# Will this change to a Trainium2 kernel pass its check?

The kernel runs 3 model parts in a row (fnetb, mingru, cerebras) on the 8 cores of one Trainium2 chip. It is written with Tile and Bass and kept as a source tree under src/, which a build step joins into one file. The check builds it, runs it in the instruction-level simulator with the race detector on, and compares the outputs with a reference. The source before the change passes.

## The change

~~~diff
--- a/src/cerebras/dense.py
+++ b/src/cerebras/dense.py
@@ -4,7 +4,7 @@
 from src.cerebras.config import UP_BIAS
 GELU = mybir.ActivationFunctionType.Gelu_apprx_tanh
 def up(core, ready):
-    c, mem, counts = core, core.mem, []
+    c, mem = core, core.mem
     w = [c.stream.use(f"cu{k}") for k in range(6)]
     waits(c.PE, ready)
     for n in range(3):
@@ -18,34 +18,27 @@
         for f in (0, 1):
             i = 2 * n + f
             ins = c.ACT.activation(mem["hidden3"][:, i, :], bank[:, 128 * f : 128 * f + 128], GELU, bias=c.columns.col(UP_BIAS, i), scale=1.0)
-        counts.append(c.act.by(ins))
+        wait(c.POOL, c.act, c.act.by(ins))
         ring.done(c, 4 + n, c.act)
+        mine, theirs = mem["hidden3"][:, 2 * n : 2 * n + 2, :].rearrange("p a t -> p (a t)"), mem[f"all_hidden{n}"]
+        c.links.gather(c.links.hidden[n], theirs[:], mine, settle=n == 2)
+        c.holds(c.pool, mem["hidden3"], theirs)
     c.stream.free(*(f"cu{k}" for k in range(6)))
     c.holds(c.pe, mem["h2_t"], *c.bank[4:7])
     c.holds(c.act, mem["hidden3"], mem["cols"])
-    return counts
-def down(core, counts):
-    c, mem = core, core.mem
+def down(core):
+    c, mem, out = core, core.mem, core.bank[0][:, 0:192]
     w = [c.stream.use(f"cd{k}") for k in range(6)]
-    mm = lambda q, f: c.PE.matmul(
-        c.bank[q][:, 0:384], lhsT=mem["hidden3"][:, f, :], rhs=w[f][:, 384 * q : 384 * q + 384], start=f == 0, stop=f == 5, skip_group_check=True
-    )
-    for f in range(4):
-        wait(c.PE, c.act, counts[f // 2])
-        for q in range(4):
-            mm(q, f)
-    wait(c.PE, c.act, counts[2])
-    for q in (2, 3, 1, 0):
-        mm(q, 4)
-        v = c.pe.by(mm(q, 5))
-        eng, tick = ((c.ACT, c.act), (c.DVE, c.dve))[q % 2]
-        wait(eng, c.pe, v)
-        out = mem["partial"][:, 384 * q : 384 * q + 384]
-        v = tick.by(eng.tensor_copy(out, c.bank[q][:, 0:384]) if q % 2 else eng.copy(out, c.bank[q][:, 0:384]))
-        c.holds(tick, mem["partial"], c.bank[q])
-        wait(c.POOL, tick, v)
-        c.links.scatter(c.links.parts, (2 * q, 2 * q + 1), mem["parts"], lambda s: mem["partial"][:, 192 * s : 192 * s + 192])
+    wait(c.PE, *c.late.now)
+    c.PE.matmul(out, lhsT=mem["ones"][:], rhs=mem["end_bias"][:], start=True, stop=False)
+    for n in range(3):
+        wait(c.PE, *c.links.hidden[n].now)
+        for r in range(8):
+            for f in (0, 1):
+                chunk, lhsT = 6 * r + 2 * n + f, mem[f"all_hidden{n}"][:, r, 128 * f : 128 * f + 128]
+                ins = c.PE.matmul(out, lhsT=lhsT, rhs=w[chunk // 8][:, chunk % 8, :], start=False, stop=n == 2 and r == 7 and f == 1)
+    v = c.pe.by(ins)
     c.stream.free(*(f"cd{k}" for k in range(6)))
-    c.links.parts.arrives(96)
-    c.holds(c.pe, mem["hidden3"], *c.bank[0:4])
+    c.holds(c.pe, *c.names("ones", "end_bias", "all_hidden0", "all_hidden1", "all_hidden2"), c.bank[0])
+    return v
 
--- a/src/cerebras/finish.py
+++ b/src/cerebras/finish.py
@@ -1,18 +1,12 @@
 from concourse import mybir
 from src.common.tick import wait
 A = mybir.AluOpType
-def finish(core):
-    c, mem, out = core, core.mem, core.bank[4][:, 0:192]
-    wait(c.PE, *c.late.now)
-    c.PE.matmul(out, lhsT=mem["ones"][:], rhs=mem["end_bias"][:], start=True, stop=False)
-    wait(c.PE, *c.links.parts.now)
-    for r in range(8):
-        ins = c.PE.matmul(out, lhsT=mem["ident"][:], rhs=mem["parts"][:, r, :], start=False, stop=r == 7)
-    wait(c.DVE, c.pe, c.pe.by(ins))
-    v = c.dve.by(c.DVE.tensor_tensor(mem["y_own"][:], out, mem["x_own"][:], op=A.add))
+def finish(core, summed):
+    c, mem = core, core.mem
+    wait(c.DVE, c.pe, summed)
+    v = c.dve.by(c.DVE.tensor_tensor(mem["y_own"][:], c.bank[0][:, 0:192], mem["x_own"][:], op=A.add))
     wait(c.POOL, c.dve, v)
     c.links.to_root(2, lambda r: mem["all_y"][:, r, :], mem["y_own"][:])
-    c.holds(c.pe, *c.names("parts", "ident", "ones", "end_bias"), c.bank[4])
-    c.holds(c.dve, *c.names("x_own", "y_own"), c.bank[4])
-    c.holds(c.pool, *c.names("partial", "y_own", "all_y"))
+    c.holds(c.dve, *c.names("x_own", "y_own"), c.bank[0])
+    c.holds(c.pool, *c.names("y_own", "all_y"))
 
--- a/src/cerebras/plan.py
+++ b/src/cerebras/plan.py
@@ -4,15 +4,15 @@
     "parity": ("const", 6624, (128, 192), BF),
     "flipped_keys": ("keys", 0, (128, 192, 128), BF), "values": ("values", 0, (128, 96, 256), BF),
     "row_in": ("act", 16896, (64, 768), BF), "rows_in": ("act", 23040, (64, 768), BF), "stat_in": ("act", 39584, (64, 8), F32),
-    "raw_in": ("act", 39616, (64, 12), F32), "all_mix": ("act", 25728, (128, 8, 192), BF), "parts": ("act", 25728, (128, 8, 192), BF),
-    "all_x": ("act", 6144, (128, 8, 102), F32), "x_sent": ("act", 29600, (128, 102), F32), "h_t": ("act", 3072, (128, 12, 64), BF), "q_t": ("act", 4608, (128, 192), BF),
+    "raw_in": ("act", 39616, (64, 12), F32), "all_mix": ("act", 25728, (128, 8, 192), BF),
+    "all_x": ("act", 18432, (128, 8, 102), F32), "x_sent": ("act", 29600, (128, 102), F32), "h_t": ("act", 3072, (128, 12, 64), BF), "q_t": ("act", 4608, (128, 192), BF),
     "k_t": ("act", 4992, (128, 192), BF), "qk": ("act", 5376, (128, 192), F32), "new_v": ("act", 24576, (64, 384), BF),
     "spread": ("act", 25344, (64, 3, 64), BF), "scores": ("act", 0, (128, 192), F32), "weights": ("act", 768, (64, 384), F32),
     "twice": ("act", 23040, (64, 3, 2, 128), BF), "weights_t": ("act", 37728, (128, 2, 192), BF), "mix_t": ("act", 38496, (128, 192), BF),
     "x_own": ("act", 28800, (128, 192), F32), "end_bias": ("act", 30368, (1, 192), BF),
     "x_slice": ("act", 30752, (128, 192), BF), "peak": ("act", 31136, (64, 16), F32), "y_own": ("act", 31200, (128, 192), BF),
     "wide_rows": ("act", 31584, (128, 1536), BF), "h2_t": ("act", 0, (128, 12, 128), BF), "hidden3": ("act", 3072, (128, 6, 128), BF),
-    "partial": ("act", 34656, (128, 1536), BF), "all_y": ("act", 0, (128, 8, 192), BF),
+    **{f"all_hidden{n}": ("act", 6144 + 4096 * n, (128, 8, 256), BF) for n in range(3)}, "all_y": ("act", 0, (128, 8, 192), BF),
 }
 def two_by_two(source):
     return source.rearrange("b h s e -> (b h s e)").rearrange("(q p x) -> p q x", p=128, x=256)
@@ -27,7 +27,7 @@
     return [(f"c{n}{k}", fours(f"cerebras_w_{n}")[k], (128, 4, 384), 2) for n in "qkv" for k in range(3)]
 def dense(ins):
     up = ins["cerebras_w_up"].rearrange("(k c p) d -> k p c d", p=128, c=2)
-    down = ins["cerebras_w_down"].rearrange("(k p) d -> k p d", p=128)
+    down = ins["cerebras_w_down"].rearrange("(k c p) d -> k p c d", p=128, c=8)
     rows = [("co", ins["cerebras_w_o"].rearrange("(c p) d -> p c d", p=128), (128, 12, 192), 3)]
-    return rows + [(f"cu{k}", up[k], (128, 2, 768), 2) for k in range(6)] + [(f"cd{k}", down[k], (128, 1536), 2) for k in range(6)]
+    return rows + [(f"cu{k}", up[k], (128, 2, 768), 2) for k in range(6)] + [(f"cd{k}", down[k], (128, 8, 192), 2) for k in range(6)]
 
--- a/src/common/exchange.py
+++ b/src/common/exchange.py
@@ -13,7 +13,8 @@
         self.core = core
         self.sent, self.lent, self.cast, self.read = (tick(n) for n in ("sent", "lent", "cast", "read"))
         self.pair, self.shared = ([tick(f"{n}{e}") for e in range(4)] for n in ("pair", "shared"))
-        self.ends, self.mix, self.x, self.parts = (tick(n) for n in ("ends_in", "mix_in", "x_in", "parts_in"))
+        self.ends, self.mix, self.x = (tick(n) for n in ("ends_in", "mix_in", "x_in"))
+        self.hidden = [tick(f"hidden_in{n}") for n in range(3)]
         self.rows, self.slices = tick("rows_in"), tick("slices_in")
         self.hello = tick("hello")
         self.root = [tick(f"root{i}") for i in range(3)]
@@ -25,30 +26,25 @@
         arrived.arrives(16)
         read.arrives(16)
         return c.pool.by(c.POOL.nop())
-    def gather(self, arrived, theirs, mine):
-        self.broadcast(arrived, theirs, mine, repeat="R p f -> S p R f")
-    def broadcast(self, arrived, theirs, mine, **pattern):
+    def gather(self, arrived, theirs, mine, settle=True):
         c, G = self.core, self.core.POOL
-        G.remote_dma_broadcast_einops(theirs, mine, arrived.sem, self.cast.sem, **pattern)
+        G.remote_dma_broadcast_einops(theirs, mine, arrived.sem, self.cast.sem, repeat="R p f -> S p R f")
         self.cast.arrives(G.remote_dma_broadcast_local_sem_inc)
         arrived.arrives(16)
-        wait(G, *self.cast.now)
+        if settle:
+            wait(G, *self.cast.now)
         c.pool.by(G.nop())
-    def arms(self, send, landed=None, settle=True):
+    def arms(self, send, landed):
         c, after = self.core, dict(self.reads)
         for arm in c.POOL.switch_core_id(n=ARMS):
             rank = arm.logical % 8
             sent = send(arm, rank)
             after[rank] = self.reads[rank] + sent
-            if sent and settle:
+            if sent:
                 c.POOL.wait_ge(self.read.sem, after[rank])
-            if landed:
-                landed(rank)
+            landed(rank)
         self.reads = after
         return c.pool.by(c.POOL.nop())
-    def scatter(self, arrived, ranks, theirs, mine):
-        send = lambda arm, rank: sum(self.transfer(arm, s, arrived, theirs[:, rank], mine(s)) for s in ranks)
-        return self.arms(send, settle=False)
     def transfer(self, arm, rank, arrived, theirs, mine):
         to = route(arm, rank)
         self.core.POOL.remote_dma(theirs, mine, arrived.sem, self.read.sem, **to)
--- a/src/main.py
+++ b/src/main.py
@@ -11,7 +11,7 @@
         "cerebras_w_q": (None, GROUP), "cerebras_w_k": (None, GROUP), "cerebras_w_v": (None, GROUP), "cerebras_b_q": (GROUP,),
         "cerebras_b_k": (GROUP,), "cerebras_b_v": (GROUP,), "cerebras_k_past": (PAIR, GROUP, None, None),
         "cerebras_v_past": (PAIR, GROUP, None, None), "cerebras_w_o": (None, ALL), "cerebras_b_o": (ALL,),
-        "cerebras_w_up": (None, ALL), "cerebras_b_up": (ALL,), "cerebras_w_down": (ALL, None), "cerebras_b_down": (ALL,),
+        "cerebras_w_up": (None, ALL), "cerebras_b_up": (ALL,), "cerebras_w_down": (None, ALL), "cerebras_b_down": (ALL,),
     }
 def tile_stack_fnetb_mingru_cerebras_kernel(tc, ins, outs):
     run(tc, ins, outs)
--- a/src/schedule.py
+++ b/src/schedule.py
@@ -154,6 +154,6 @@
     c.holds(c.pool, gathers[1])
     c.stream.pump()
     warm(c, 90)
-    dense.down(c, dense.up(c, widen.flip(c, widen.normalize(c))))
-    last.finish(c)
+    dense.up(c, widen.flip(c, widen.normalize(c)))
+    last.finish(c, dense.down(c))
 
~~~

## Review

The diff moves all_x to byte 18432 of "act", adds all_hidden0 to all_hidden2 from 6144 with 4096 bytes each, and drops parts and partial. Which tiles of src/cerebras/plan.py share those bytes, and how are the weight tiles declared?

~~~text
$ cat -n src/cerebras/plan.py | sed -n '1,40p'
1	from src.common.arena import BF, F32
2	TENSORS = {
3	    "v_bias": ("const", 5440, (1, 384), BF), "o_bias": ("const", 6208, (1, 192), BF), "ones32": ("const", 6592, (128, 1), F32),
4	    "parity": ("const", 6624, (128, 192), BF),
5	    "flipped_keys": ("keys", 0, (128, 192, 128), BF), "values": ("values", 0, (128, 96, 256), BF),
6	    "row_in": ("act", 16896, (64, 768), BF), "rows_in": ("act", 23040, (64, 768), BF), "stat_in": ("act", 39584, (64, 8), F32),
7	    "raw_in": ("act", 39616, (64, 12), F32), "all_mix": ("act", 25728, (128, 8, 192), BF), "parts": ("act", 25728, (128, 8, 192), BF),
8	    "all_x": ("act", 6144, (128, 8, 102), F32), "x_sent": ("act", 29600, (128, 102), F32), "h_t": ("act", 3072, (128, 12, 64), BF), "q_t": ("act", 4608, (128, 192), BF),
9	    "k_t": ("act", 4992, (128, 192), BF), "qk": ("act", 5376, (128, 192), F32), "new_v": ("act", 24576, (64, 384), BF),
10	    "spread": ("act", 25344, (64, 3, 64), BF), "scores": ("act", 0, (128, 192), F32), "weights": ("act", 768, (64, 384), F32),
11	    "twice": ("act", 23040, (64, 3, 2, 128), BF), "weights_t": ("act", 37728, (128, 2, 192), BF), "mix_t": ("act", 38496, (128, 192), BF),
12	    "x_own": ("act", 28800, (128, 192), F32), "end_bias": ("act", 30368, (1, 192), BF),
13	    "x_slice": ("act", 30752, (128, 192), BF), "peak": ("act", 31136, (64, 16), F32), "y_own": ("act", 31200, (128, 192), BF),
14	    "wide_rows": ("act", 31584, (128, 1536), BF), "h2_t": ("act", 0, (128, 12, 128), BF), "hidden3": ("act", 3072, (128, 6, 128), BF),
15	    "partial": ("act", 34656, (128, 1536), BF), "all_y": ("act", 0, (128, 8, 192), BF),
16	}
17	def two_by_two(source):
18	    return source.rearrange("b h s e -> (b h s e)").rearrange("(q p x) -> p q x", p=128, x=256)
19	def keys(ins, first, last):
20	    source = two_by_two(ins["cerebras_k_past"])
21	    return [(f"key{i}", source[:, 6 * i : 6 * i + 6, :], (128, 6, 256), 2) for i in range(first, last)]
22	def values(ins, tensor, first, last, key):
23	    source = two_by_two(ins["cerebras_v_past"])
24	    return [(f"value{i}", source[:, 6 * i : 6 * i + 6, :], tensor, tensor[:, 6 * i : 6 * i + 6, :], key) for i in range(first, last)]
25	def heads(ins):
26	    fours = lambda name: ins[name].rearrange("(k c p) d -> k p c d", p=128, c=4)
27	    return [(f"c{n}{k}", fours(f"cerebras_w_{n}")[k], (128, 4, 384), 2) for n in "qkv" for k in range(3)]
28	def dense(ins):
29	    up = ins["cerebras_w_up"].rearrange("(k c p) d -> k p c d", p=128, c=2)
30	    down = ins["cerebras_w_down"].rearrange("(k p) d -> k p d", p=128)
31	    rows = [("co", ins["cerebras_w_o"].rearrange("(c p) d -> p c d", p=128), (128, 12, 192), 3)]
32	    return rows + [(f"cu{k}", up[k], (128, 2, 768), 2) for k in range(6)] + [(f"cd{k}", down[k], (128, 1536), 2) for k in range(6)]
~~~

In plan.py, all_hidden0 to all_hidden2 cover act bytes 6144 to 18432, row_in covers 16896 to 18432, and all_x now covers 18432 to 21696. Which other files place tiles in "act", and who names all_x, row_in and the arena's regions?

~~~text
$ grep -rnE '"act"|all_x|row_in|x_sent|stat_in|TENSORS|all_hidden|\barena\b' src
src/schedule.py:6:from src.common.arena import BF
src/schedule.py:122:    v = c.links.fan_out(c.links.rows, c.mem["row_in"][:], lambda r: keep[64 * (r % 2) : 64 * (r % 2) + 64, :])
src/schedule.py:125:    c.holds(c.pool, *c.names("keep", "row_in", "x_slice"))
src/common/arena.py:3:REGION = {"const": (0, 7168), "keys": (7168, 49152), "values": (56320, 49152), "ring": (105472, 67584), "act": (173056, 39744)}
src/common/arena.py:8:        nc.alloc_sbuf_tensor("arena", [128, END], mybir.dt.uint8)
src/common/core.py:1:from src.common.arena import Arena
src/common/core.py:11:        self.pe, self.act, self.dve, self.pool = (Tick(tc, n) for n in ("pe", "act", "dve", "pool"))
src/common/stream.py:1:from src.common.arena import REGION
src/common/shared.py:1:from src.common.arena import BF, F32
src/common/shared.py:3:    "xt0": ("act", 0, (128, 2, 6, 128), BF), "xt1": ("act", 3072, (128, 2, 6, 128), BF), "hidden": ("act", 6144, (128, 12, 256), BF),
src/common/shared.py:4:    "send": ("act", 12288, (128, 768), BF), "rows": ("act", 13824, (128, 768), BF), "keep": ("act", 15360, (128, 768), BF),
src/common/shared.py:5:    **{f"recv{e}": ("act", 16896 + 1536 * e, (128, 768), BF) for e in range(4)},
src/common/shared.py:6:    "stat": ("act", 39424, (128, 8), F32), "raw": ("act", 39456, (128, 12), F32), "spare": ("act", 39520, (128, 8), F32),
src/common/shared.py:7:    "square_sums": ("act", 39552, (128, 2), F32),
src/common/consts.py:2:from src.common.arena import BF, F32
src/common/columns.py:2:from src.common.arena import BF, F32
src/fnetb/plan.py:1:from src.common.arena import BF, F32
src/fnetb/plan.py:3:TENSORS = {
src/fnetb/plan.py:7:    "wide": ("values", LATER + 9216, (128, 768), F32), "gain_row": ("act", 23040, (1, 768), BF), "bias_row": ("act", 24576, (1, 768), BF),
src/plan.py:9:    for table in (consts.PLAN, columns.PLAN, shared.PLAN, fnetb.TENSORS, mingru.TENSORS, cerebras.TENSORS):
src/mingru/plan.py:1:from src.common.arena import BF, F32
src/mingru/plan.py:3:TENSORS = {
src/mingru/plan.py:9:    "carry": ("values", LATER + 23264, (128, 2, 6), F32), "step_t": ("act", 35680, (12, 128), F32), "steps_t": ("act", 31584, (12, 8, 128), F32), "opened": ("act", 3072, (128, 2, 512), BF),
src/cerebras/intake.py:6:    c, x = core, core.mem["row_in"]
src/cerebras/widen.py:2:from src.common.arena import BF
src/cerebras/widen.py:7:    c, mem, x, rows = core, core.mem, core.mem["all_x"], core.mem["wide_rows"]
src/cerebras/plan.py:1:from src.common.arena import BF, F32
src/cerebras/plan.py:2:TENSORS = {
src/cerebras/plan.py:6:    "row_in": ("act", 16896, (64, 768), BF), "rows_in": ("act", 23040, (64, 768), BF), "stat_in": ("act", 39584, (64, 8), F32),
src/cerebras/plan.py:7:    "raw_in": ("act", 39616, (64, 12), F32), "all_mix": ("act", 25728, (128, 8, 192), BF), "parts": ("act", 25728, (128, 8, 192), BF),
src/cerebras/plan.py:8:    "all_x": ("act", 6144, (128, 8, 102), F32), "x_sent": ("act", 29600, (128, 102), F32), "h_t": ("act", 3072, (128, 12, 64), BF), "q_t": ("act", 4608, (128, 192), BF),
src/cerebras/plan.py:9:    "k_t": ("act", 4992, (128, 192), BF), "qk": ("act", 5376, (128, 192), F32), "new_v": ("act", 24576, (64, 384), BF),
src/cerebras/plan.py:10:    "spread": ("act", 25344, (64, 3, 64), BF), "scores": ("act", 0, (128, 192), F32), "weights": ("act", 768, (64, 384), F32),
src/cerebras/plan.py:11:    "twice": ("act", 23040, (64, 3, 2, 128), BF), "weights_t": ("act", 37728, (128, 2, 192), BF), "mix_t": ("act", 38496, (128, 192), BF),
src/cerebras/plan.py:12:    "x_own": ("act", 28800, (128, 192), F32), "end_bias": ("act", 30368, (1, 192), BF),
src/cerebras/plan.py:13:    "x_slice": ("act", 30752, (128, 192), BF), "peak": ("act", 31136, (64, 16), F32), "y_own": ("act", 31200, (128, 192), BF),
src/cerebras/plan.py:14:    "wide_rows": ("act", 31584, (128, 1536), BF), "h2_t": ("act", 0, (128, 12, 128), BF), "hidden3": ("act", 3072, (128, 6, 128), BF),
src/cerebras/plan.py:15:    "partial": ("act", 34656, (128, 1536), BF), "all_y": ("act", 0, (128, 8, 192), BF),
src/cerebras/out.py:1:from src.common.arena import BF
src/cerebras/out.py:19:    c, mem, x = core, core.mem, core.mem["x_sent"]
(43 lines in all)
~~~

The grep pointed to src/common/shared.py lines 3 to 5: hidden, send, rows, keep and recv0 to recv3 fill act bytes 6144 to 23040. src/schedule.py line 122 fans out keep. In which order does schedule.py use these tiles, and what stands before dense.up?

~~~text
$ cat -n src/schedule.py | sed -n '84,159p'
84	    c.links.to_root(0, lambda r: gather[128 * r : 128 * r + 128, :], mem["keep"][:])
85	    c.holds(c.pool, mem["keep"], gather)
86	    c.holds(c.dve, mem["keep"])
87	    c.holds(c.act, mem["keep"])
88	    preload.preload(c, F.Sigmoid)
89	    waits(c.PE, ready[0])
90	    begun = sides.begin(c, mem["xt1"])
91	    waits(c.PE, ready[1])
92	    joined = carry.join(c, gates.forget_and_feed(c, mem["xt1"], lambda f: None))
93	    sided = sides.end(c, mem["xt1"], begun)
94	    carry.exchange(c, joined)
95	    c.stream.pump()
96	    prepared = trail.prepare(c, sided)
97	    c.keys.flip("aaaaaaaaaaaa")
98	    counts = trail.trail(c, carry.combine(c, carry.receive(c)), prepared)
99	    warm(c, 10)
100	    c.stream.pump()
101	    product = lambda s: out.product(c, s, "go", 6, lambda f: (c.dve, counts[s, f]), "out_bias")
102	    sums.send(c, 2, product(1))
103	    product(0)
104	def gated_part(c):
105	    mem = c.mem
106	    c.keys.flip("aaaaaa")
107	    summed = sums.receive(c, 2)
108	    c.stream.pump()
109	    ready = turn_over(c, 2, summed, mingru.EPS, False, mem["xt0"], mingru.MLP_GAIN, keep=mem["keep"], flips="aaaa", idle=12)
110	    counts = gated.up(c, mem["xt0"], ready)
111	    c.stream.pump()
112	    product = lambda s: out.product(c, s, "md", 8, lambda f: (c.dve, counts[f // 2, s]))
113	    sums.send(c, 3, product(1))
114	    product(0)
115	def hand_over(c):
116	    summed = sums.receive(c, 3)
117	    a, d = sums.copy(c, 0, c.mem["keep"], [n for _, n in summed])
118	    wait(c.POOL, c.act, a)
119	    wait(c.POOL, c.dve, d)
120	    keep = c.mem["keep"]
121	    c.stream.pump()
122	    v = c.links.fan_out(c.links.rows, c.mem["row_in"][:], lambda r: keep[64 * (r % 2) : 64 * (r % 2) + 64, :])
123	    c.marks["rows"] = (c.pool, v)
124	    c.sliced = c.links.fan_out(c.links.slices, c.mem["x_slice"][:], lambda r: keep[:, 192 * (r % 4) : 192 * (r % 4) + 192])
125	    c.holds(c.pool, *c.names("keep", "row_in", "x_slice"))
126	    return v
127	def attention(c, arrived, gather):
128	    mem = c.mem
129	    prepare.build(c)
130	    c.links.to_root(1, lambda r: gather[128 * r : 128 * r + 128, :], mem["keep"][:])
131	    c.holds(c.pool, mem["keep"])
132	    c.stream.pump()
133	    while c.keys.n < BANKS:
134	        c.keys.flip("ad"[c.keys.n % 2])
135	        c.stream.pump()
136	    normalized = intake.normalize(c, arrived)
137	    warm(c, 24)
138	    ready = intake.flip(c, normalized)
139	    warm(c, 12)
140	    q, k = heads.query_and_key(c, ready)
141	    v = heads.value(c)
142	    preload.preload(c, F.Exp)
143	    multiplied = scores.multiply(c, q, k)
144	    scored = scores.cached(c, c.keys, q)
145	    new = scores.new(c, multiplied)
146	    c.stream.pump()
147	    d, a, spread = weights.rows(c, scored, new)
148	    mix.new(c, spread, v)
149	    mixed = mix.cached(c, weights.columns(c, d, a))
150	    preload.preload(c, F.Gelu_apprx_tanh)
151	    mix.exchange(c, mixed)
152	def dense_part(c, gathers):
153	    output.exchange(c, output.project(c))
154	    c.holds(c.pool, gathers[1])
155	    c.stream.pump()
156	    warm(c, 90)
157	    dense.down(c, dense.up(c, widen.flip(c, widen.normalize(c))))
158	    last.finish(c)
~~~

schedule.py lines 115 to 158 show keep leaving at 122, 124 and 130, and output.exchange at 153 before widen and dense.up at 157. From the grep hit at src/cerebras/out.py line 19: what does each core wait for before its broadcast into all_x?

~~~text
$ cat -n src/cerebras/out.py | sed -n '1,40p'
1	from src.common.arena import BF
2	from src.common.tick import wait
3	def project(core):
4	    c, mem, out = core, core.mem, core.bank[0][:, 0:192]
5	    w = c.stream.use("co")
6	    wait(c.PE, c.pool, c.sliced)
7	    c.PE.matmul(out, lhsT=mem["ident"][:], rhs=mem["x_slice"][:], start=True, stop=False)
8	    c.PE.matmul(out, lhsT=mem["ones"][:], rhs=mem["o_bias"][:], start=False, stop=False)
9	    wait(c.PE, *c.links.mix.now)
10	    for head in range(12):
11	        g, i = divmod(head, 3)
12	        lhsT = mem["all_mix"][:, 2 * g : 2 * g + 2, :].rearrange("p r (b h) -> p h (r b)", h=3)[:, i]
13	        ins = c.PE.matmul(out, lhsT=lhsT, rhs=w[:, head, :], start=False, stop=head == 11)
14	    v = c.pe.by(ins)
15	    c.stream.free("co")
16	    c.holds(c.pe, *c.names("ident", "x_slice", "ones", "o_bias", "all_mix"), c.bank[0])
17	    return v
18	def exchange(core, summed):
19	    c, mem, x = core, core.mem, core.mem["x_sent"]
20	    out = c.bank[0][:, 0:192]
21	    wait(c.DVE, c.pe, summed)
22	    c.DVE.tensor_copy(x[:, 0:96].bitcast(BF), out)
23	    v = c.dve.by(c.DVE.bn_stats(x[:, 96:102], out))
24	    c.dve.by(c.DVE.tensor_copy(mem["x_own"][:], out))
25	    wait(c.POOL, c.dve, v)
26	    c.links.gather(c.links.x, mem["all_x"][:], x[:])
27	    c.holds(c.dve, x, mem["x_own"], c.bank[0])
28	    c.holds(c.pool, x, mem["all_x"])
~~~

The grep pointed to src/cerebras/widen.py line 7, which names all_x and wide_rows. Which engines read all_x and write h2_t, what do they wait for, and which holds name these tiles after the receive and flip?

~~~text
$ cat -n src/cerebras/widen.py | sed -n '1,45p'
1	from src.common import norm
2	from src.common.arena import BF
3	from src.common.flip import gained
4	from src.common.tick import wait
5	from src.cerebras.config import EPS, MLP_BIAS, MLP_GAIN
6	def normalize(core):
7	    c, mem, x, rows = core, core.mem, core.mem["all_x"], core.mem["wide_rows"]
8	    for eng in (c.DVE, c.ACT):
9	        wait(eng, *c.links.x.now)
10	    v = norm.aggregate(c, x[:, :, 96:102], EPS, True)
11	    wait(c.ACT, c.dve, v)
12	    wait(c.DVE, c.dve, v)
13	    ready = [None] * 4
14	    for i in (0, 1):
15	        for j, scale, tick in ((2 + i, norm.on_act, c.act), (i, norm.on_dve, c.dve)):
16	            to = rows[:, 384 * j : 384 * j + 384].rearrange("p (r d) -> p r d", r=2)
17	            ready[j] = (tick, scale(c, to, x[:, 2 * j : 2 * j + 2, 0:96].bitcast(BF), True))
18	    for tick in (c.dve, c.act):
19	        c.holds(tick, x, rows, mem["stat"])
20	    return ready
21	def flip(core, ready):
22	    c, mem, flipped = core, core.mem, {}
23	    for j in (0, 2, 1, 3):
24	        wait(c.PE, *ready[j])
25	        for i in range(3):
26	            at = 384 * j + 128 * i
27	            ins = c.PE.matmul(c.bank[j][:, 128 * i : 128 * i + 128], lhsT=mem["wide_rows"][:, at : at + 128], rhs=mem["ident"][:], start=True, stop=True)
28	        flipped[j] = c.pe.by(ins)
29	    for j in range(4):
30	        eng, tick = (c.ACT, c.act) if j >= 2 else (c.DVE, c.dve)
31	        wait(eng, c.pe, flipped[j])
32	        for i in range(3):
33	            k = 3 * j + i
34	            ins = gained(c, j >= 2, mem["h2_t"][:, k, :], c.bank[j][:, 128 * i : 128 * i + 128], c.columns.col(MLP_GAIN, k), c.columns.col(MLP_BIAS, k))
35	        tick.by(ins)
36	        c.holds(tick, mem["h2_t"], mem["cols"], c.bank[j])
37	    c.holds(c.pe, *c.names("wide_rows", "ident"), *c.bank[0:4])
38	    return [c.dve.now, c.act.now]
~~~

out.py 21 to 26 show the broadcast into all_x after project; widen.py 8 to 9 and 36 to 38 show readers waiting for links.x and the DVE and ACT counts returned. From c.links.gather in the diff: which waits end each send, so that send, keep and hidden3 are no longer read by a transfer?

~~~text
$ cat -n src/common/exchange.py | sed -n '1,80p'
1	from concourse.libnrt import PhysicalAddress
2	from concourse.replica_groups import get_dma_mask_from_physical, logical_to_physical_core_id
3	from src.common.tick import Tick, wait
4	ARMS = 128
5	def route(arm, rank):
6	    there = PhysicalAddress.from_phys(logical_to_physical_core_id(arm.logical - arm.logical % 8 + rank))
7	    return dict(pid=there.pnc, routing_id=there.rid, dma_engine_mask=get_dma_mask_from_physical(arm.pa.phys, there.phys))
8	def engines(to):
9	    return bin(to["dma_engine_mask"]).count("1")
10	class Links:
11	    def __init__(self, core):
12	        tick = lambda name: Tick(core.tc, name, fresh=True)
13	        self.core = core
14	        self.sent, self.lent, self.cast, self.read = (tick(n) for n in ("sent", "lent", "cast", "read"))
15	        self.pair, self.shared = ([tick(f"{n}{e}") for e in range(4)] for n in ("pair", "shared"))
16	        self.ends, self.mix, self.x, self.parts = (tick(n) for n in ("ends_in", "mix_in", "x_in", "parts_in"))
17	        self.rows, self.slices = tick("rows_in"), tick("slices_in")
18	        self.hello = tick("hello")
19	        self.root = [tick(f"root{i}") for i in range(3)]
20	        self.reads = dict.fromkeys(range(8), 0)
21	    def to_pair(self, arrived, read, theirs, mine):
22	        c = self.core
23	        for arm in c.POOL.switch_core_id(n=ARMS):
24	            c.POOL.remote_dma(theirs, mine, arrived.sem, read.sem, **route(arm, arm.logical % 8 ^ 1))
25	        arrived.arrives(16)
26	        read.arrives(16)
27	        return c.pool.by(c.POOL.nop())
28	    def gather(self, arrived, theirs, mine):
29	        self.broadcast(arrived, theirs, mine, repeat="R p f -> S p R f")
30	    def broadcast(self, arrived, theirs, mine, **pattern):
31	        c, G = self.core, self.core.POOL
32	        G.remote_dma_broadcast_einops(theirs, mine, arrived.sem, self.cast.sem, **pattern)
33	        self.cast.arrives(G.remote_dma_broadcast_local_sem_inc)
34	        arrived.arrives(16)
35	        wait(G, *self.cast.now)
36	        c.pool.by(G.nop())
37	    def arms(self, send, landed=None, settle=True):
38	        c, after = self.core, dict(self.reads)
39	        for arm in c.POOL.switch_core_id(n=ARMS):
40	            rank = arm.logical % 8
41	            sent = send(arm, rank)
42	            after[rank] = self.reads[rank] + sent
43	            if sent and settle:
44	                c.POOL.wait_ge(self.read.sem, after[rank])
45	            if landed:
46	                landed(rank)
47	        self.reads = after
48	        return c.pool.by(c.POOL.nop())
49	    def scatter(self, arrived, ranks, theirs, mine):
50	        send = lambda arm, rank: sum(self.transfer(arm, s, arrived, theirs[:, rank], mine(s)) for s in ranks)
51	        return self.arms(send, settle=False)
52	    def transfer(self, arm, rank, arrived, theirs, mine):
53	        to = route(arm, rank)
54	        self.core.POOL.remote_dma(theirs, mine, arrived.sem, self.read.sem, **to)
55	        return engines(to)
56	    def fan_out(self, arrived, theirs, mine):
57	        G, transfer = self.core.POOL, self.transfer
58	        send = lambda arm, rank: sum(transfer(arm, r, arrived, theirs, mine(r)) for r in range(8)) if rank == 0 else 0
59	        return self.arms(send, lambda rank: G.wait_ge(arrived.sem, 16 if rank < 4 else 8))
60	    def to_root(self, i, theirs, mine):
61	        G, arrived = self.core.POOL, self.root[i]
62	        send = lambda arm, rank: self.transfer(arm, 0, arrived, theirs(rank), mine)
63	        return self.arms(send, lambda rank: G.wait_ge(arrived.sem, 96) if rank == 0 else None)
64	    def greet(self):
65	        c, t = self.core, self.core.mem["hello"]
66	        v = c.dve.by(c.DVE.memset(t[:, 0:8], 0.0))
67	        wait(c.POOL, c.dve, v)
68	        send = lambda arm, rank: self.transfer(arm, rank ^ 1, self.hello, t[:, 8:16], t[:, 0:8])
69	        self.arms(send, lambda rank: c.POOL.wait_ge(self.hello.sem, 16))
70	        c.holds(c.dve, t)
71	        c.holds(c.pool, t)
~~~

exchange.py lines 35 and 44 wait for sends in gather and arms; to_pair at 21 to 27 returns with no wait. Send at act 12288 goes under all_hidden0 or all_hidden1: who calls to_pair with send or recv tiles, and where are sent and lent waited for?

~~~text
$ grep -rnE 'to_pair|\.sent\b|\.lent\b|links\.(pair|shared|cast|read)\b|"send"|"recv|recv\{|"rows"\]|def (holds|names)|late\b|parts\b' src
src/schedule.py:123:    c.marks["rows"] = (c.pool, v)
src/common/sums.py:22:    c, out, into = core, core.mem["send"], core.mem[f"recv{e}"]
src/common/sums.py:24:        wait(eng, *c.links.sent.now)
src/common/sums.py:28:    c.links.to_pair(c.links.pair[e], c.links.sent, into[:], out[:])
src/common/sums.py:31:    c, counts, came = core, [], core.mem[f"recv{e}"]
src/common/sums.py:32:    wait(c.PE, *c.links.pair[e].now)
src/common/sums.py:42:    c.links.to_pair(c.links.shared[e], c.links.lent, xt[:, 1], xt[:, 0])
src/common/sums.py:44:    return [ready, [c.links.shared[e].now]]
src/common/flip.py:12:    c, rows, ident = core, core.mem["rows"], core.mem["ident"]
src/common/flip.py:24:        wait(eng, *c.links.lent.now)
src/common/core.py:12:        self.first, self.small, self.late = (Tick(tc, n) for n in ("first", "small", "late"))
src/common/core.py:20:        self.listed = [self.pe, self.act, self.dve, self.pool, self.first, self.small, self.late, *self.cached]
src/common/core.py:22:        self.together = [self.first, self.small, self.late, *self.table]
src/common/core.py:30:    def holds(self, tick, *tensors):
src/common/core.py:33:    def names(self, *names):
src/common/shared.py:4:    "send": ("act", 12288, (128, 768), BF), "rows": ("act", 13824, (128, 768), BF), "keep": ("act", 15360, (128, 768), BF),
src/common/shared.py:5:    **{f"recv{e}": ("act", 16896 + 1536 * e, (128, 768), BF) for e in range(4)},
src/common/consts.py:22:    core.late.by(core.SP.dma_start(out=core.mem[name][:], in_=row(core, vector)), 16)
src/common/consts.py:23:    core.holds(core.late, core.mem[name])
src/common/exchange.py:14:        self.sent, self.lent, self.cast, self.read = (tick(n) for n in ("sent", "lent", "cast", "read"))
src/common/exchange.py:16:        self.ends, self.mix, self.x, self.parts = (tick(n) for n in ("ends_in", "mix_in", "x_in", "parts_in"))
src/common/exchange.py:21:    def to_pair(self, arrived, read, theirs, mine):
src/fnetb/down.py:15:            wait(c.PE, *c.late.now)
src/fnetb/tables.py:21:    wait(c.PE, *c.late.now)
src/fnetb/finish.py:27:        ins = c.ACT.activation(mem["rows"][:, at], mem["keep"][:, at], SQUARE, scale=768**-0.5, accum_out=total[:, h : h + 1])
src/mingru/out.py:11:            terms.append((mem["ones"][:], lambda h: mem[bias][:, 384 * h : 384 * h + 384], c.late.now))
src/cerebras/mix.py:24:    waits(c.POOL, [c.links.sent.now, c.links.lent.now])
src/cerebras/plan.py:7:    "raw_in": ("act", 39616, (64, 12), F32), "all_mix": ("act", 25728, (128, 8, 192), BF), "parts": ("act", 25728, (128, 8, 192), BF),
src/cerebras/dense.py:47:        c.links.scatter(c.links.parts, (2 * q, 2 * q + 1), mem["parts"], lambda s: mem["partial"][:, 192 * s : 192 * s + 192])
src/cerebras/dense.py:49:    c.links.parts.arrives(96)
src/cerebras/finish.py:6:    wait(c.PE, *c.late.now)
src/cerebras/finish.py:8:    wait(c.PE, *c.links.parts.now)
src/cerebras/finish.py:10:        ins = c.PE.matmul(out, lhsT=mem["ident"][:], rhs=mem["parts"][:, r, :], start=False, stop=r == 7)
src/cerebras/finish.py:15:    c.holds(c.pe, *c.names("parts", "ident", "ones", "end_bias"), c.bank[4])
src/cerebras/heads.py:34:    wait(c.PE, *c.late.now)
~~~

src/cerebras/mix.py line 24 makes POOL wait for sent and lent, so the send at 12288 is over before any mix leaves. The diff leaves two hidden broadcasts unsettled, each 256 columns of BF wide. Where does the library define the broadcast, and which limits or queue rules does it state?

~~~text
$ grep -rnE 'remote_dma_broadcast|outstanding|in.flight|MAX_REMOTE|broadcast_local_sem|local_sem_inc' lib/concourse
(library or docs, not printed)
~~~

The grep pointed to lib/concourse/bass.py lines 811 to 870 for the broadcast; none of its shown lines stated a limit on pending sends. Which rules on width and pending sends does that definition state, measured against three sends of a 128 by 256 source?

~~~text
$ cat -n lib/concourse/bass.py | sed -n '800,872p'
(library or docs, not printed)
~~~

bass.py 811 to 846 only forwards to Rust and states no limit on width or pending sends, so that question stays open. From the grep hits at src/common/core.py lines 12 to 33: what do holds and names do, and does a list of ticks need the new hidden ticks?

~~~text
$ cat -n src/common/core.py | sed -n '1,70p'
1	from src.common.arena import Arena
2	from src.common.columns import Columns
3	from src.common.exchange import Links
4	from src.common.stream import Stream
5	from src.common.tick import Tick
6	class Core:
7	    def __init__(self, tc, ins, outs):
8	        self.tc, self.nc, self.ins, self.outs = tc, tc.nc, ins, outs
9	        nc = tc.nc
10	        self.PE, self.ACT, self.DVE, self.POOL, self.SP = nc.tensor, nc.scalar, nc.vector, nc.gpsimd, nc.sync
11	        self.pe, self.act, self.dve, self.pool = (Tick(tc, n) for n in ("pe", "act", "dve", "pool"))
12	        self.first, self.small, self.late = (Tick(tc, n) for n in ("first", "small", "late"))
13	        self.cached = [Tick(tc, f"cached{i}") for i in range(6)]
14	        self.table = [Tick(tc, f"table{i}") for i in range(5)]
15	        self.mem = Arena(nc)
16	        self.bank = self.mem.banks
17	        self.columns = Columns(self)
18	        self.stream = Stream(self)
19	        self.links = Links(self)
20	        self.listed = [self.pe, self.act, self.dve, self.pool, self.first, self.small, self.late, *self.cached]
21	        self.listed += self.table + self.stream.landed
22	        self.together = [self.first, self.small, self.late, *self.table]
23	        self.free = {}
24	        self.marks = {}
25	        self.evacuated = [[] for _ in range(8)]
26	        self.kept = 0
27	        self.held = {}
28	    def section(self, name):
29	        return Section(self, name)
30	    def holds(self, tick, *tensors):
31	        assert tick.n > tick.base, tick.name
32	        self.held.update({(id(t), tick.name): (tick, tick.n, t) for t in tensors})
33	    def names(self, *names):
34	        return [self.mem[n] for n in names]
35	class Section:
36	    def __init__(self, core, name):
37	        self.core, self.name = core, name
38	    def __enter__(self):
39	        c = self.core
40	        for t in c.listed:
41	            t.base, t.seen = t.n, {}
42	        self.done, c.held = {}, {}
43	        self.ctx = c.tc.tile_critical(name=self.name, done=self.done)
44	        return self.ctx.__enter__()
45	    def __exit__(self, *error):
46	        c = self.core
47	        for tick, n, t in c.held.values():
48	            n = tick.n if tick in c.together else n
49	            self.done.setdefault((tick.sem, n - tick.base), []).append(t[:])
50	        for t in c.listed:
51	            if t.n > t.base:
52	                self.done.setdefault((t.sem, t.n - t.base), [])
53	        return self.ctx.__exit__(*error)
~~~

core.py 30 to 49 show holds records tile release per section, and line 20 lists no link tick, so the hidden ticks need no entry. From mix.py 24, intake.py 6 and up's hidden lines: what orders the mix send, and which lines read row_in and take banks 4 to 6?

~~~text
$ grep -rnE '\bx\[|gather|\bPOOL\b|ring\b|waits\(|bank = |normalized\[|spread\[|by\(ins\)' src/cerebras
src/cerebras/mix.py:12:    waits(c.PE, [t.now for t in c.cached])
src/cerebras/mix.py:17:    wait(c.DVE, c.pe, c.pe.by(ins))
src/cerebras/mix.py:24:    waits(c.POOL, [c.links.sent.now, c.links.lent.now])
src/cerebras/mix.py:25:    wait(c.POOL, c.dve, mixed)
src/cerebras/mix.py:26:    c.links.gather(c.links.mix, mem["all_mix"][:], mem["mix_t"][:])
src/cerebras/intake.py:7:    pieces = [x[:, 0:384], x[:, 384:768]]
src/cerebras/intake.py:23:        flipped.append(c.pe.by(ins))
src/cerebras/intake.py:29:        tick.by(ins)
src/cerebras/widen.py:10:    v = norm.aggregate(c, x[:, :, 96:102], EPS, True)
src/cerebras/widen.py:17:            ready[j] = (tick, scale(c, to, x[:, 2 * j : 2 * j + 2, 0:96].bitcast(BF), True))
src/cerebras/widen.py:28:        flipped[j] = c.pe.by(ins)
src/cerebras/widen.py:35:        tick.by(ins)
src/cerebras/dense.py:2:from src.common import ring
src/cerebras/dense.py:9:    waits(c.PE, ready)
src/cerebras/dense.py:11:        bank = ring.take(c, 4 + n)
src/cerebras/dense.py:17:        wait(c.ACT, c.pe, c.pe.by(ins))
src/cerebras/dense.py:21:        counts.append(c.act.by(ins))
src/cerebras/dense.py:22:        ring.done(c, 4 + n, c.act)
src/cerebras/dense.py:46:        wait(c.POOL, tick, v)
src/cerebras/finish.py:11:    wait(c.DVE, c.pe, c.pe.by(ins))
src/cerebras/finish.py:13:    wait(c.POOL, c.dve, v)
src/cerebras/weights.py:13:    v = c.pe.by(ins)
src/cerebras/weights.py:41:    wait(c.DVE, c.pe, c.pe.by(ins))
src/cerebras/scores.py:10:        waits(c.PE, c.evacuated[i])
src/cerebras/scores.py:13:    wait(c.DVE, c.pe, c.pe.by(ins))
src/cerebras/scores.py:31:    v = c.pe.by(ins)
src/cerebras/heads.py:10:    waits(c.PE, ready)
src/cerebras/heads.py:17:        counts[n] = c.pe.by(ins)
src/cerebras/heads.py:38:    v = c.pe.by(ins)
src/cerebras/out.py:14:    v = c.pe.by(ins)
src/cerebras/out.py:22:    c.DVE.tensor_copy(x[:, 0:96].bitcast(BF), out)
src/cerebras/out.py:23:    v = c.dve.by(c.DVE.bn_stats(x[:, 96:102], out))
src/cerebras/out.py:25:    wait(c.POOL, c.dve, v)
src/cerebras/out.py:26:    c.links.gather(c.links.x, mem["all_x"][:], x[:])
src/cerebras/keys.py:1:from src.common import ring
src/cerebras/keys.py:13:            bank = ring.take(c, at)
src/cerebras/keys.py:19:            v = c.pe.by(ins)
src/cerebras/keys.py:27:            ring.done(c, at, tick)
~~~

mix.py 24 to 26 put the waits for sent and lent, and for mixed, ahead of the mix send; dense.py 11 takes banks 4 to 6 but ring.take itself was not shown. intake.py line 7 reads row_in, which all_hidden2 now overwrites: which engines read it, and does PE await each of them?

~~~text
$ cat -n src/cerebras/intake.py | sed -n '1,32p'
1	from src.common import norm
2	from src.common.flip import gained
3	from src.common.tick import wait
4	from src.cerebras.config import BIAS, EPS, GAIN
5	def normalize(core, arrived):
6	    c, x = core, core.mem["row_in"]
7	    pieces = [x[:, 0:384], x[:, 384:768]]
8	    v = norm.stats(c, pieces, EPS, True, [(c.pool, arrived)] * 2, of="_in")
9	    wait(c.ACT, c.pool, arrived)
10	    counts = norm.scale(c, pieces, True, v, of="_in")
11	    c.holds(c.dve, x)
12	    c.holds(c.act, x)
13	    return counts
14	def flip(core, counts):
15	    c, mem = core, core.mem
16	    wait(c.PE, c.dve, counts[0])
17	    wait(c.PE, c.act, counts[1])
18	    flipped = []
19	    for h in (0, 1):
20	        for i in range(3):
21	            at = 128 * (3 * h + i)
22	            ins = c.PE.matmul(c.bank[h][:, 64 * i : 64 * i + 64], lhsT=mem["rows_in"][:, at : at + 128], rhs=mem["ident"][0:64, 0:64], start=True, stop=True)
23	        flipped.append(c.pe.by(ins))
24	    for h, eng, tick in ((0, c.DVE, c.dve), (1, c.ACT, c.act)):
25	        wait(eng, c.pe, flipped[h])
26	        for i in range(3):
27	            for j in (3 * h + i, 6 + 3 * h + i):
28	                ins = gained(c, h, mem["h_t"][:, j, :], c.bank[h][:, 64 * i : 64 * i + 64], c.columns.col(GAIN, j), c.columns.col(BIAS, j))
29	        tick.by(ins)
30	        c.holds(tick, mem["h_t"], c.bank[h], mem["cols"])
31	    c.holds(c.pe, *c.names("rows_in", "ident"), c.bank[0], c.bank[1])
32	    return [c.dve.now, c.act.now]
~~~

intake.py 11 to 17 hold row_in for DVE and ACT, and PE waits for both counts. What does the check return for the changed kernel? Open: a library limit on pending broadcasts, ring.take, the bodies of norm and warm, and sums.py 33 to 38. No printed line makes any of these fire.

## Verdict

1. The change gathers hidden3 in three broadcasts and sums 48 chunks in bank 0, replacing the scatter of partial sums.
2. Layout: all_hidden0 to all_hidden2 fill act 6144 to 18432 (6144 + 3 * 4096). all_x fills 18432 to 21696 (8 * 102 * 4 = 3264 bytes). They touch each other without overlap, but lie over hidden, send, rows, keep, row_in and recv.
3. Old tenants: to_root at schedule.py 130 ends its read of keep through exchange.py 44; mix.py 24 awaits sent and lent before the mix broadcast; intake.py 16 to 17 make PE await the row_in readers. Hidden sends follow links.x (widen.py 8 to 9), which follows links.mix (out.py 9). sums.py 33 to 38 were not read; schedule.py 116 to 119 likely cover recv3.
4. Bank 0: widen.py 30 to 38 return the DVE and ACT counts, and dense.py 9 makes PE await them before down starts there.
5. Counts: hidden has a separate tick per n. The cast wait at n = 2 covers three pending sends, with no wait between that a mixed count could meet. hidden3 slices are disjoint.
6. all_y over h2_t: a sender needs the root's hidden2, sent after the root's PE read h2_t.
7. Order: chunk 6r + 2n + f matches the new row split by 8; POOL awaits ACT, and PE finishes up before awaiting hidden, so no cycle shows.
8. The heaviest risk is an unread library limit on pending broadcasts; it stays open but likely does not fire.

Forecast: passes.

## The check

~~~text
tile_stack_fnetb_mingru_cerebras.py: 53 modules, 1645 lines
Relative error of output 0 in the simulator: 3.646e-03
Relative error of output 1 in the simulator: 6.246e-03
Relative error of output 2 in the simulator: 7.351e-03
1 passed
~~~

## What the pass rests on

The changed kernel passed with errors of 3.646e-03, 6.246e-03 and 7.351e-03, so the pending broadcasts were accepted. The placement of all_x at act 18432 is the choice tested next: does the kernel fail with all_x back at 6144, under all_hidden0?

The new offset of all_x keeps it out of the range of all_hidden0 (6144 to 10240). At 6144 all_x ends at 9408, inside that range. widen.py 8 to 17 let a core go on once its own links.x count is met, so a fast core may broadcast its hidden0 while another still reads all_x in norm.aggregate or the scaling. Nothing that was read makes the sender wait for those reads. The race detector should report a remote write against a read of all_x.

~~~diff
--- a/src/cerebras/plan.py
+++ b/src/cerebras/plan.py
@@ -5,7 +5,7 @@
     "flipped_keys": ("keys", 0, (128, 192, 128), BF), "values": ("values", 0, (128, 96, 256), BF),
     "row_in": ("act", 16896, (64, 768), BF), "rows_in": ("act", 23040, (64, 768), BF), "stat_in": ("act", 39584, (64, 8), F32),
     "raw_in": ("act", 39616, (64, 12), F32), "all_mix": ("act", 25728, (128, 8, 192), BF),
-    "all_x": ("act", 18432, (128, 8, 102), F32), "x_sent": ("act", 29600, (128, 102), F32), "h_t": ("act", 3072, (128, 12, 64), BF), "q_t": ("act", 4608, (128, 192), BF),
+    "all_x": ("act", 6144, (128, 8, 102), F32), "x_sent": ("act", 29600, (128, 102), F32), "h_t": ("act", 3072, (128, 12, 64), BF), "q_t": ("act", 4608, (128, 192), BF),
     "k_t": ("act", 4992, (128, 192), BF), "qk": ("act", 5376, (128, 192), F32), "new_v": ("act", 24576, (64, 384), BF),
     "spread": ("act", 25344, (64, 3, 64), BF), "scores": ("act", 0, (128, 192), F32), "weights": ("act", 768, (64, 384), F32),
     "twice": ("act", 23040, (64, 3, 2, 128), BF), "weights_t": ("act", 37728, (128, 2, 192), BF), "mix_t": ("act", 38496, (128, 192), BF),
~~~

Data race: the simulator should stop with RaceCondition, likely naming the all_hidden0 broadcast of one core against a DVE or ACT read of all_x on another core at act bytes 6144 to 9408.

~~~text
tile_stack_fnetb_mingru_cerebras.py: 53 modules, 1645 lines
E   concourse.bass_interp.WorkerRaceCondition: Worker process crashed during simulation: 1 (exit code 1), 2 (exit code 1), 3 (exit code 1), 5 (exit code 1), 6 (exit code 1), 7 (exit code 1)
E   Worker 1 raised bass_rust.RaceCondition: Multi-core race on timed_kernel/all_hidden0_173: prior op issued by core 0, current op issued by core 4 (detected on core 0)
E   WRITE(timed_kernel/all_hidden0_173) without proper synchronization with prior op READ(timed_kernel/all_x_152) which is core 0 DVE instruction #207, but this WRITE is only synchronized with core 0 DVE instructions through #205.
E   Prior Instruction I-6863 : DVE BNStatsAggregate wait:S[x_in]>=16 out=[dt.float32@timed_kernel/stat_110_set:[[8, 128], [1, 2]]] in=[dt.float32@timed_kernel/all_x_152_set+96:[[816, 128], [102, 8], [1, 6]]]  update:S[dve]++1 layer=timed_kernel
E   Current Instruction I-6954 :  PL RemoteDMABroadcastHostgenTriggerAnt wait:S[act]>=100 out=[dt.bfloat16@timed_kernel/all_hidden0_173_set:[[2048, 128], [1, 2048]]] in=[dt.bfloat16@timed_kernel/hidden3_172_set:[[768, 128], [1, 256]]] contiguous_bytes=512 remote_sem=158 remote_sem_name=hidden_in0 local_sem_update=SyncUpdate(sync_type='semaphore', id=145, ant_name='cast', update_mode='sem-add-imm', update_value=16, update_reg=None) src_stride_d=0 src_stride_i=262144 src_stride_j=0 dst_stride_s=512 dst_stride_i=262144 dst_stride_j=0 dim_i=128 dim_j=1 dst_shared=False cce=0 cce_dtype=0 replica_group_size=8 port_peer_only=False  layer=timed_kernel
E   Prior READ AP: PhysicalAccessPattern(ap=[[816, 128], [102, 8], [1, 6]], offset=96, dtype=dt.float32, dynamic_ap_info=None, memref='timed_kernel/all_x_152', memsetref='timed_kernel/all_x_152_set', shape_register=None, bass_ap=None)
E   Current WRITE AP: PhysicalAccessPattern(ap=[[2048, 128], [1, 256]], offset=1024, dtype=dt.bfloat16, dynamic_ap_info=None, memref='timed_kernel/all_hidden0_173', memsetref='timed_kernel/all_hidden0_173_set', shape_register=None, bass_ap=None)
E   Shadow view of prior READ:2197
E   Shadow view of current WRITE:2251
E   Prior Instruction Traceback:
E     File "test_sim_stack_fnetb_mingru_cerebras.py", line 1161, in test_tile_stack_fnetb_mingru_cerebras
E       _rtest()
E     File "test_sim_stack_fnetb_mingru_cerebras.py", line 867, in test_tile_stack_fnetb_mingru_cerebras
E       _ret = tile_stack_fnetb_mingru_cerebras_kernel(tc, ins, outs)
E     File "src/main.py:17, in tile_stack_fnetb_mingru_cerebras_kernel
E       schedule__run(tc, ins, outs)
E     File "src/schedule.py:25, in schedule__run
E       schedule__dense_part(c, gathers)
E     File "src/schedule.py:157, in schedule__dense_part
E       cerebras_dense__up(c, cerebras_widen__flip(c, cerebras_widen__normalize(c)))
E     File "src/cerebras/widen.py:10, in cerebras_widen__normalize
E       v = common_norm__aggregate(c, x[:, :, 96:102], cerebras_config__EPS, True)
E     File "src/common/norm.py:27, in common_norm__aggregate
E       v = c.dve.by(c.DVE.bn_aggr(st[:, 0:2], raw))
E   Current Instruction Traceback:
E     File "test_sim_stack_fnetb_mingru_cerebras.py", line 1161, in test_tile_stack_fnetb_mingru_cerebras
E       _rtest()
E     File "test_sim_stack_fnetb_mingru_cerebras.py", line 867, in test_tile_stack_fnetb_mingru_cerebras
E       _ret = tile_stack_fnetb_mingru_cerebras_kernel(tc, ins, outs)
E     File "src/main.py:17, in tile_stack_fnetb_mingru_cerebras_kernel
E       schedule__run(tc, ins, outs)
E     File "src/schedule.py:25, in schedule__run
E       schedule__dense_part(c, gathers)
E     File "src/schedule.py:157, in schedule__dense_part
E       cerebras_dense__up(c, cerebras_widen__flip(c, cerebras_widen__normalize(c)))
E     File "src/cerebras/dense.py:24, in cerebras_dense__up
E       c.links.gather(c.links.hidden[n], theirs[:], mine, settle=n == 2)
E     File "src/common/exchange.py:31, in gather
E       G.remote_dma_broadcast_einops(theirs, mine, arrived.sem, self.cast.sem, repeat="R p f -> S p R f")
E     File "concourse/bass.py", line 830, in remote_dma_broadcast_einops
E   (The other workers' errors are in this exception's `raised`, and on stderr.)
1 failed
~~~

## Why

The change passes with its new tiles laid over older ones. all_x moves to act byte 18432, where all_hidden2 ends, so no hidden broadcast lands on it. With all_x back at 6144, the run stopped with RaceCondition: core 4's broadcast into all_hidden0 met core 0's DVE read of all_x in norm.aggregate, instruction 207, while the write was synchronized with core 0's DVE through 205. That run isolates the offset; the older tenants, such as row_in and keep, bank 0 and the unsettled sends were not tested apart.

In these runs, a remote write over bytes another core had read held where the writer had first awaited a message that core sent after its reads, and failed where that core had sent its x message before reading all_x.

Read before the verdict: src/cerebras/plan.py:1-40, src/schedule.py:84-159, src/cerebras/out.py:1-40, src/cerebras/widen.py:1-45, src/common/exchange.py:1-80, lib/concourse/bass.py:800-872, src/common/core.py:1-70, src/cerebras/intake.py:1-32.
